# Will this change to a Trainium2 kernel pass its check?

The kernel runs 3 model parts in a row (unet, mamba780, pythia1b) on the 8 cores of one Trainium2 chip. It is written with Tile and Bass and kept as a source tree under src/, which a build step joins into one file. The check builds it, runs it in the instruction-level simulator with the race detector on, and compares the outputs with a reference. The source before the change passes.

## The change

~~~diff
--- a/src/common/arena.py
+++ b/src/common/arena.py
@@ -1,12 +1,12 @@
 from contextlib import contextmanager
 from src.common.kernel import BF, F32, P
-BASE, END = 16512, 229344
-SIZES = dict(CONST=8192, UW=33280, UG=23040, UA=19968, MO=9216, PK=49152, MA=27648, MW=29568, YT=7680, SPARE=4960)
+BASE, END = 16640, 229344
+SIZES = dict(CONST=8192, UW=33280, UG=23040, UA=19968, MO=9216, PK=49152, MA=27648, MW=29696, YT=7680, SPARE=4832)
 START, _at = {}, BASE
 for _name, _size in SIZES.items():
     START[_name] = _at
     _at += _size
-assert _at <= END, _at
+assert _at <= END and not any(x % 256 for x in START.values()), START
 def pack(region, byte, tensors):
     rows = []
     for name, shape, dtype in tensors:
--- a/src/common/exchange.py
+++ b/src/common/exchange.py
@@ -7,17 +7,17 @@
     return k.pool.remote_dma_broadcast_einops(dst, src, remote_sem=arrived, local_sem=local, rearrange=pattern)
 def arrival(k, n, piece):
     return k.sem(f"ag{n % 2}{piece}")
-def gather160(k, n, buf, col, wide, fold, cut, sem, value):
+def gather160(k, n, buf, wide, fold, cut, sem, value):
     width = wide.shape[1]
     js = width // 128
     local = k.sem("agl")
     def straight(piece, a, b):
-        to_all(k, buf[:, 0:8, col + a : col + b], wide[:, a:b], "R p t -> S p R t", arrival(k, n, piece), local)
+        to_all(k, buf[:, 0:8, a:b], wide[:, a:b], "R p t -> S p R t", arrival(k, n, piece), local)
     k.pool.wait_ge(sem, value - 1)
     straight("A", 0, cut)
     k.pool.wait_ge(sem, value)
     for h in range(2):
-        to_all(k, buf[:, 8 + h, col : col + width], fold[h : 32 * js : 2, :], "R (j c) t -> S (R c) (j t)", arrival(k, n, "F"), local, j=js)
+        to_all(k, buf[:, 8 + h, 0:width], fold[h : 32 * js : 2, :], "R (j c) t -> S (R c) (j t)", arrival(k, n, "F"), local, j=js)
     straight("B", cut, width)
 def engines(rank):
     mask = get_cc_xor_peer_info(rank, rank).peer_dma_mask
--- a/src/mamba/config.py
+++ b/src/mamba/config.py
@@ -6,7 +6,7 @@
 CHUNKS = 10
 EXTRA = 4
 FOLD = ((0, 10, 128), (1, 11, 96), (8, 12, 16), (9, 13, 16))
-Z, U, BC, DT, DT_END, WIDTH = 0, 384, 768, 1024, 1030, 1056
+Z, U, BC, WIDTH = 0, 384, 768, 1024
 EPS = 1e-5
 MASK = -(2.0**100)
 EIGHT = ("core_a", "core_b", "hbm")
--- a/src/mamba/plan.py
+++ b/src/mamba/plan.py
@@ -1,11 +1,11 @@
 from concourse import bass
 from src.common.arena import pack
 from src.common.kernel import BF, F32, P
-from src.mamba.config import BC, CH, CHUNKS, DT, DT_END, EXTRA, LAST, MINE, ROWS, U, WIDTH, Z
+from src.mamba.config import BC, CH, CHUNKS, EXTRA, HEADS, LAST, MINE, ROWS, U, WIDTH, Z
 from src.unet.plan import LOADS as UNET_LOADS
 KC = CHUNKS + EXTRA
 PLAN = pack("CONST", 4096, [("tri", (P, 128), F32), ("ones_f", (P, 128), F32), ("mask4", (P, 512), BF), ("mask_f", (P, 512), F32)])
-PLAN += pack("MW", 0, [("win", (P, KC, WIDTH), BF)])
+PLAN += pack("MW", 0, [("win", (P, KC, WIDTH), BF), ("wdt", (P, KC, HEADS), BF)])
 PLAN += pack("CONST", 1632, [("tri_bf", (P, 128), BF), ("dah", (P, 18), BF), ("dal", (P, 18), BF), ("gT24", (P, 3, 32), BF)])
 PLAN += pack("MO", 0, [("wor", (P, 3, CH), BF)])
 PLAN += pack("UG", 0, [("rx", (ROWS, 3, CH), BF), ("r24", (96, 2, CH), BF), ("link", (P, 384), BF), ("put2", (P, 2, 128), BF), ("pb", (P, 2, CH), BF),
@@ -45,7 +45,7 @@
         out += [_rows(win[:, :, at : at + n], src[0:1280]), _extra(win[:, :, at : at + n], src)]
     return out
 def dt_loads(k):
-    dst, src = k.sb["win"][:, :, DT:DT_END], k.ins["mamba780_w_dt"]
+    dst, src = k.sb["wdt"], k.ins["mamba780_w_dt"]
     return _rows(dst, src[0:1280]) + _extra(dst, src)
 def output_loads(k):
     by = k.ins["mamba780_w_o"].rearrange("(m p) n -> p m n", p=128)
--- a/src/mamba/prep.py
+++ b/src/mamba/prep.py
@@ -2,7 +2,7 @@
 from src.common.kernel import ALU, BF
 from src.common.stream import RING, TURN, ring
 from src.common.turn import columns as turned, turn
-from src.mamba.config import DT_END, FOLD, MASK
+from src.mamba.config import FOLD, MASK
 from src.mamba.plan import L_BC, L_BCX, L_U, L_UX, L_Z, L_ZX, vectors
 NVEC = 13
 def columns_begin(k):
@@ -59,12 +59,15 @@
     for i in (L_Z, L_ZX, L_U, L_UX, L_BC, L_BCX):
         v.wait_ge(ring(k, i), TURN * (i // RING + 1))
     for ch in range(10):
-        w = s["win"][:, ch, 0:DT_END]
+        w = s["win"][:, ch]
         v.tensor_scalar(w, w, s["gcol"][:, ch : ch + 1], None, ALU.mult).then_inc(k.sem("mp.w"), 1)
+    w = s["wdt"][:, 0:10]
+    v.tensor_tensor(w, w, s["gcol"][:, 0:10].unsqueeze(2).to_broadcast([128, 10, 6]), ALU.mult).then_inc(k.sem("mp.w"), 1)
 def repeats(k):
     s, v = k.sb, k.dve
-    v.wait_ge(k.sem("mp.w"), 10)
-    for ch, x, rows in FOLD:
-        w = s["win"][0:rows, ch, 0:DT_END]
-        v.scalar_tensor_tensor(w, s["win"][0:rows, x, 0:DT_END], s["gcol"][0:rows, x : x + 1], w, ALU.mult, ALU.add).then_inc(k.sem("mp.w"), 1)
+    v.wait_ge(k.sem("mp.w"), 11)
+    for name in ("win", "wdt"):
+        for ch, x, rows in FOLD:
+            w = s[name][0:rows, ch]
+            v.scalar_tensor_tensor(w, s[name][0:rows, x], s["gcol"][0:rows, x : x + 1], w, ALU.mult, ALU.add).then_inc(k.sem("mp.w"), 1)
 
--- a/src/mamba/proj.py
+++ b/src/mamba/proj.py
@@ -1,16 +1,16 @@
 from src.common.project import pieces, whole
-from src.mamba.config import BC, DT, DT_END, MINE, U, Z
+from src.mamba.config import BC, MINE, U, Z
 from src.mamba.norm import GATHER
 def first(k, banks):
     y, w = k.sb["yT"], k.sb["win"]
-    k.pe.wait_ge(k.sem("mp.w"), 14)
+    k.pe.wait_ge(k.sem("mp.w"), 19)
     pieces(k, GATHER, 48, 256, 384, [
         (bank, lambda ch, at=at: w[:, ch, at : at + 128], lambda ch, a, b: y[:, ch, a:b], k.sem("mj.pe")) for bank, at in zip(banks, (U, BC, BC + 128))])
 def dt(k, bank):
-    y, w = k.sb["yT"], k.sb["win"]
+    y, w = k.sb["yT"], k.sb["wdt"]
     k.pe.wait_ge(k.sem("un.y"), 4)
     for i in range(3):
-        whole(k, bank[:, 6 * i : 6 * i + 6], lambda ch: y[:, ch, 128 * i : 128 * i + 128], lambda ch: w[:, ch, DT:DT_END], k.sem("mj.pe"))
+        whole(k, bank[:, 6 * i : 6 * i + 6], lambda ch: y[:, ch, 128 * i : 128 * i + 128], lambda ch: w[:, ch], k.sem("mj.pe"))
 def channels(k, bank, at):
     whole(k, bank[:, 0:384], lambda ch: k.sb["win"][:, ch, at : at + 128], lambda ch: k.sb["yT"][:, ch], k.sem("mj.pe"))
 def gate(k, bank, i, sem, value):
--- a/src/pythia/plan.py
+++ b/src/pythia/plan.py
@@ -7,7 +7,7 @@
 PLAN += pack("MA", 0, [("kp", (P, TOK, HEAD), BF)])
 PLAN += pack("UW", 0, [("wup", (P, CHUNKS, 128 * UP), BF)])
 PLAN += [("wdown", (P, UP, 2048), BF, "MW", 0), ("pwo", (P, 2, 2048), BF, "MW", 32768)]
-PLAN += pack("SPARE", 3712, [("prow", (NROWS, 128), BF), ("pcol", (P, NROWS), F32), ("rot", (64, 64), BF)])
+PLAN += pack("SPARE", 3584, [("prow", (NROWS, 128), BF), ("pcol", (P, NROWS), F32), ("rot", (64, 64), BF)])
 PLAN += pack("UA", 1280, [("y2row", (TOK, 2048), BF)])
 PLAN += pack("UA", 6400, [
     ("xT", (P, CHUNKS, TOK), BF), ("ha", (P, CHUNKS, TOK), BF), ("hm", (P, CHUNKS, TOK), BF), ("pgain", (P, 4, CHUNKS, TOK), BF), ("pt1", (P, CHUNKS, TOK), BF),
--- a/src/schedule.py
+++ b/src/schedule.py
@@ -40,7 +40,7 @@
     prep.diagonals(k)
     warm(k, 18, k.ps[5])
     attention.run(k, p_prep.dmas)
-    conv.send(k, 3, "gB", 256)
+    conv.send(k, 3, "gB")
     prep.gains(k)
     prep.repeats(k)
     k.pe.wait_ge(k.sem("un.h"), 8)
--- a/src/unet/config.py
+++ b/src/unet/config.py
@@ -1,8 +1,8 @@
 POS, CH, HEADS, HEAD = 512, 1280, 20, 64
 MINE = CH // 8
 CHUNKS = 10
-PITCH, COL = 576, 32
-CUT = 272
+CUT = 256
+TAPS = (1, 0, 2)
 EIGHT, PAIRS = ("core_a", "core_b", "hbm"), ("core_a", "core_b")
 VECTORS = ("g_r1", "b_r1", "b_c1c", "time", "g_r2", "b_r2", "b_c2c", "g_at", "b_at", "b_o")
 G1, B1, S1, TIME, G2, B2, S2, GA, BA, BO, ZERO = range(11)
--- a/src/unet/conv.py
+++ b/src/unet/conv.py
@@ -2,34 +2,33 @@
 from src.common.groupnorm import DVE_STEPS, combine, moments, moments_both
 from src.common.kernel import ACT, ALU, BF
 from src.common.stream import RING, TURN, ring
-from src.unet.config import B1, B2, BA, CHUNKS, COL, CUT, G1, G2, GA, S1, S2, ZERO
+from src.unet.config import B1, B2, BA, CHUNKS, CUT, G1, G2, GA, POS, S1, S2, TAPS, ZERO
 from src.unet import load
 from src.unet.plan import L_C1, L_C2
 def convolve(k, c, w, first, g, wide, fold, between=None):
     pe, cv = k.pe, k.sem("un.cv")
     def taps(chunks, a, b, begin, end):
-        for j in range(3):
-            i = first + j
+        for n, j in enumerate(TAPS):
+            i, lo, hi = first + n, max(a, 1 - j), min(b, POS + 1 - j)
             pe.wait_ge(ring(k, i), TURN * (i // RING + 1))
             for ch in chunks:
-                at = COL - 1 + j
-                mm = pe.matmul(wide[:, a:b], w[:, ch, j, 0:128], g[:, ch, at + a : at + b], start=(begin and j + ch == 0),
-                               stop=(end and j == 2 and ch == 7), skip_group_check=True)
+                mm = pe.matmul(wide[:, lo:hi], w[:, ch, j, 0:128], g[:, ch, lo + j - 1 : hi + j - 1], start=(begin and n + ch == 0),
+                               stop=(end and n == 2 and ch == 7), skip_group_check=True)
         return mm
     pe.wait_ge(arrival(k, c, "A"), 16)
-    taps(range(8), 0, 256, True, False)
+    taps(range(8), 0, CUT - 1, True, False)
     pe.wait_ge(arrival(k, c, "F"), 32)
-    taps((8, 9), 0, 512, False, False)
+    taps((8, 9), 0, POS, False, False)
     pe.wait_ge(arrival(k, c, "B"), 16)
-    taps(range(8), 256, 512, False, True).then_inc(cv, 1)
+    taps(range(8), CUT - 1, POS, False, True).then_inc(cv, 1)
     if between:
         between(k)
-    for j in range(3):
+    for n, j in enumerate(TAPS):
         for ch in range(CHUNKS):
             for q in range(4):
-                at = COL - 1 + j + 128 * q
-                mm = pe.matmul(fold[32 * q : 32 * q + 32, 0:128], w[:, ch, j, 128:160], g[:, ch, at : at + 128],
-                               start=(j + ch == 0), stop=(j * CHUNKS + ch == 29), tile_position=(0, 32 * q))
+                lo, hi = max(128 * q, 1 - j), min(128 * q + 128, POS + 1 - j)
+                mm = pe.matmul(fold[32 * q : 32 * q + 32, lo - 128 * q : hi - 128 * q], w[:, ch, j, 128:160], g[:, ch, lo + j - 1 : hi + j - 1],
+                               start=(n + ch == 0), stop=(n == 2 and ch == CHUNKS - 1), tile_position=(0, 32 * q))
     mm.then_inc(cv, 1)
 def activate(k, n, src0, src1, func):
     s, a, h = k.sb, k.act, k.sem("un.h")
@@ -39,8 +38,8 @@
     a.activation(s["h0"][:], src0, func, bias=s["gn_bi"][:, 0:1], scale=s["gn_sc"][:, 0:1]).then_inc(h, 1)
     a.wait_ge(k.sem("gn.dv"), DVE_STEPS * n + 20)
     a.activation(s["h1"][:], src1, func, bias=s["gn_bi"][:, 1:2], scale=s["gn_sc"][:, 1:2]).then_inc(h, 1)
-def send(k, n, buf, cut):
-    gather160(k, n, k.sb[buf], COL, k.sb["h0"][:], k.sb["h1"], cut, k.sem("un.h"), 2 * n + 2)
+def send(k, n, buf):
+    gather160(k, n, k.sb[buf], k.sb["h0"][:], k.sb["h1"], CUT, k.sem("un.h"), 2 * n + 2)
 def block1(k):
     s, vec, v, a = k.sb, k.sb["vec"], k.dve, k.act
     wide, fold = k.ps[0][:].bitcast(BF)[:, 0:512], k.ps[1][:].bitcast(BF)[:, 0:128]
@@ -53,7 +52,7 @@
     a.copy(s["x0"][:], wide)
     a.copy(s["x1"][:], fold)
     activate(k, 0, wide, fold, ACT.Silu)
-    send(k, 0, "gA", CUT)
+    send(k, 0, "gA")
 def convolve1(k):
     convolve(k, 0, k.sb["wc1"], L_C1, k.sb["gA"], k.ps[4], k.ps[5], load.vectors)
 def block2(k):
@@ -65,7 +64,7 @@
         moments(k, 1, a, src, vec[:, S1])
     combine(k, 1, vec[:, G2], vec[:, B2], vec[:, S1])
     activate(k, 1, wide, fold, ACT.Silu)
-    send(k, 1, "gB", CUT)
+    send(k, 1, "gB")
 def convolve2(k):
     convolve(k, 1, k.sb["wc2"], L_C2, k.sb["gB"], k.ps[2], k.ps[3])
 def block3(k):
@@ -78,5 +77,5 @@
         moments(k, 2, a, s[out][:], vec[:, ZERO])
     combine(k, 2, vec[:, GA], vec[:, BA], vec[:, ZERO])
     activate(k, 2, s["xn0"][:], s["xn1"][:], ACT.Identity)
-    send(k, 2, "gA", 256)
+    send(k, 2, "gA")
 
--- a/src/unet/load.py
+++ b/src/unet/load.py
@@ -3,7 +3,7 @@
 from src.common.turn import columns, turn as turn_blocks
 from src.common.tables import SILU, load_table
 from src.common.consts import first_table
-from src.unet.config import COL, POS, S1, TIME, VECTORS, ZERO
+from src.unet.config import S1, TIME, VECTORS, ZERO
 NV = len(VECTORS)
 def dmas(k):
     s, ins, ld = k.sb, k.ins, k.sem("in.x")
@@ -43,9 +43,6 @@
     v.memset(s["neghalf"][:], -0.5)
     v.memset(s["warm"][:], 0.0)
     v.memset(s["vec"][:, ZERO, :], 0.0)
-    for g in ("gA", "gB"):
-        v.memset(s[g][:, :, COL - 1 : COL], 0.0)
-        v.memset(s[g][:, :, COL + POS : COL + POS + 1], 0.0)
     v.wait_ge(ld, 32)
     v.tensor_copy(s["eye_bf"][:], s["eye"][:]).then_inc(dv, 1)
     wide, fold, eye = k.ps[0][:].bitcast(BF), k.ps[1][:].bitcast(BF), s["eye_bf"]
--- a/src/unet/output.py
+++ b/src/unet/output.py
@@ -3,18 +3,18 @@
 from src.common.project import folded, pieces
 from src.common.turn import columns, turn
 from src.common.stream import RING, TURN, ring
-from src.unet.config import BO, COL, MINE
+from src.unet.config import BO, CUT, MINE
 from src.unet.plan import L_O
 def project(k):
     v, s, o, y, g, w, vec = k.dve, k.sb, k.sem("un.o"), k.sem("un.y"), k.sb["gB"], k.sb["wo"], k.sb["vec"]
     k.pe.wait_ge(ring(k, L_O), TURN * (L_O // RING + 1))
-    pieces(k, 3, 32, 256, 512, [(k.ps[2], lambda ch: w[:, ch, 0:128], lambda ch, a, b: g[:, ch, COL + a : COL + b], o)])
-    folded(k, k.ps[3], lambda ch: w[:, ch, 128:160], lambda ch, j: g[:, ch, COL + 128 * j : COL + 128 * j + 128], o)
+    pieces(k, 3, 32, CUT, 512, [(k.ps[2], lambda ch: w[:, ch, 0:128], lambda ch, a, b: g[:, ch, a:b], o)])
+    folded(k, k.ps[3], lambda ch: w[:, ch, 128:160], lambda ch, j: g[:, ch, 128 * j : 128 * j + 128], o)
     v.wait_ge(o, 1)
     v.scalar_tensor_tensor(s["x0"][:], k.ps[2][:], vec[:, BO, 0:1], s["xn0"][:], ALU.add, ALU.add).then_inc(y, 1)
     v.wait_ge(o, 2)
     v.scalar_tensor_tensor(s["x1"][:], k.ps[3][:, 0:128], vec[:, BO, 1:2], s["xn1"][:], ALU.add, ALU.add).then_inc(y, 1)
-    gather160(k, 4, s["yT"], 0, s["x0"][:, 0:384], s["x1"], 256, y, 2)
+    gather160(k, 4, s["yT"], s["x0"][:, 0:384], s["x1"], CUT, y, 2)
 def turn_rows(k):
     pe, v, s, o, y = k.pe, k.dve, k.sb, k.sem("un.o"), k.sem("un.y")
     bank = k.ps[0][:].bitcast(BF)
--- a/src/unet/plan.py
+++ b/src/unet/plan.py
@@ -1,6 +1,6 @@
 from concourse import bass
 from src.common.kernel import BF, F32, P
-from src.unet.config import CHUNKS, MINE, PITCH
+from src.unet.config import CHUNKS, MINE, POS, TAPS
 PLAN = [
     ("eye", (P, 128), F32, "CONST", 0),
     ("groups", (P, 512), BF, "CONST", 512),
@@ -13,8 +13,8 @@
     ("wk", (P, CHUNKS, 192), BF, "UW", 23040),
     ("wv", (P, CHUNKS, MINE), BF, "UW", 26880),
     ("wo", (P, CHUNKS, MINE), BF, "UW", 30080),
-    ("gA", (P, CHUNKS, PITCH), BF, "UG", 0),
-    ("gB", (P, CHUNKS, PITCH), BF, "UG", 11520),
+    ("gA", (P, CHUNKS, POS), BF, "UG", 0),
+    ("gB", (P, CHUNKS, POS), BF, "UG", 10240),
     ("xt", (P, 4, MINE), BF, "UA", 0),
     ("x0", (P, 512), BF, "UA", 1280),
     ("x1", (P, 128), BF, "UA", 2304),
@@ -62,7 +62,7 @@
 def loads(k):
     s, w = k.sb, {x: k.ins[f"unet_w_{x}"] for x in ("c1", "c2", "q", "k", "v", "o")}
     odd = k.rank(k.sp) % 2
-    out = [_rows(s[f"w{c}"][:, :, j], w[c][j]) for c in ("c1", "c2") for j in range(3)]
+    out = [_rows(s[f"w{c}"][:, :, j], w[c][j]) for c in ("c1", "c2") for j in TAPS]
     for x in "qk":
         out.append(_rows(s[f"w{x}"][:, :, 0:128], w[x][:, bass.ds(odd * 192, 128)]))
         out.append(_rows(s[f"w{x}"][:, :, 128:192], w[x][:, 128:192]))
--- a/src/unet/qkv.py
+++ b/src/unet/qkv.py
@@ -1,9 +1,8 @@
 from src.common.kernel import ACT, ALU
 from src.common.project import pieces, whole
 from src.common.stream import RING, TURN, ring
-from src.unet.config import CHUNKS, COL
+from src.unet.config import CHUNKS, CUT
 from src.unet.plan import L_K, L_KS, L_Q, L_QS, L_V, L_VS
-CUT = 256
 def loaded(k, i):
     k.pe.wait_ge(ring(k, i), TURN * (i // RING + 1))
 def query_key(k):
@@ -11,13 +10,13 @@
     loaded(k, L_Q)
     loaded(k, L_K)
     pieces(k, 2, 32, CUT, 512, [
-        (k.ps[bank], lambda ch, w=k.sb[name]: w[:, ch, 0:128], lambda ch, a, b: g[:, ch, COL + a : COL + b], k.sem(done))
+        (k.ps[bank], lambda ch, w=k.sb[name]: w[:, ch, 0:128], lambda ch, a, b: g[:, ch, a:b], k.sem(done))
         for bank, name, done in ((0, "wq", "un.q1"), (1, "wk", "un.k1"))])
 def shared_query(k):
     loaded(k, L_QS)
     for ch in range(CHUNKS):
         for half in range(2):
-            at = COL + 256 * half
+            at = 256 * half
             mm = k.pe.matmul(k.ps[3][64 * half : 64 * half + 64, 0:256], k.sb["wq"][:, ch, 128:192], k.sb["gA"][:, ch, at : at + 256],
                              start=(ch == 0), stop=(ch == 9), tile_position=(0, 64 * half))
     mm.then_inc(k.sem("un.q2"), 1)
@@ -25,7 +24,7 @@
     loaded(k, L_KS)
     for ch in range(CHUNKS):
         for half in (0, 64):
-            mm = k.pe.matmul(k.ps[2][half : half + 64, :], k.sb["wk"][:, ch, 128:192], k.sb["gA"][:, ch, COL : COL + 512],
+            mm = k.pe.matmul(k.ps[2][half : half + 64, :], k.sb["wk"][:, ch, 128:192], k.sb["gA"][:, ch],
                              start=(ch == 0), stop=(ch == 9), tile_position=(0, half))
     mm.then_inc(k.sem("un.k2"), 1)
 def value(k, blocks):
@@ -34,7 +33,7 @@
     loaded(k, L_VS)
     for t in blocks:
         at = 160 * (t % 3)
-        whole(k, k.ps[4 + t // 3][:, at : at + 160], lambda ch: g[:, ch, COL + 128 * t : COL + 128 * t + 128], lambda ch: w[:, ch, :], k.sem("un.v"))
+        whole(k, k.ps[4 + t // 3][:, at : at + 160], lambda ch: g[:, ch, 128 * t : 128 * t + 128], lambda ch: w[:, ch, :], k.sem("un.v"))
 def evacuate(k, act_gap):
     s, a, v, qa, qd = k.sb, k.act, k.dve, k.sem("un.qa"), k.sem("un.qd")
     a.wait_ge(k.sem("in.dv"), 9)
~~~

## Review

The change repacks the SBUF regions, drops the padded pitch of gA and gB, splits the dt weights out of win, and raises mp.w counts. What does src/unet/plan.py place in UG, UA and UW, and which loads write wc1 and wc2?

~~~text
$ cat -n src/unet/plan.py | sed -n '1,76p'
1	from concourse import bass
2	from src.common.kernel import BF, F32, P
3	from src.unet.config import CHUNKS, MINE, PITCH
4	PLAN = [
5	    ("eye", (P, 128), F32, "CONST", 0),
6	    ("groups", (P, 512), BF, "CONST", 512),
7	    ("groups_f", (P, 512), F32, "UA", 14944),
8	    ("eye_bf", (P, 128), BF, "CONST", 2560),
9	    ("ones_bf", (P, 128), BF, "CONST", 2816),
10	    ("wc1", (P, CHUNKS, 3, MINE), BF, "UW", 0),
11	    ("wc2", (P, CHUNKS, 3, MINE), BF, "UW", 9600),
12	    ("wq", (P, CHUNKS, 192), BF, "UW", 19200),
13	    ("wk", (P, CHUNKS, 192), BF, "UW", 23040),
14	    ("wv", (P, CHUNKS, MINE), BF, "UW", 26880),
15	    ("wo", (P, CHUNKS, MINE), BF, "UW", 30080),
16	    ("gA", (P, CHUNKS, PITCH), BF, "UG", 0),
17	    ("gB", (P, CHUNKS, PITCH), BF, "UG", 11520),
18	    ("xt", (P, 4, MINE), BF, "UA", 0),
19	    ("x0", (P, 512), BF, "UA", 1280),
20	    ("x1", (P, 128), BF, "UA", 2304),
21	    ("xn0", (P, 512), F32, "UA", 2560),
22	    ("xn1", (P, 128), F32, "UA", 4608),
23	    ("h0", (P, 512), BF, "UA", 5120),
24	    ("h1", (P, 128), BF, "UA", 6144),
25	    ("vrow", (16, MINE), BF, "UA", 6400),
26	    ("vrow4", (16, 128), BF, "UA", 6720),
27	    ("vec", (P, 11, 2), F32, "UA", 6976),
28	    ("gn_st", (P, 12), F32, "UA", 7072),
29	    ("gn_mv", (P, 4), F32, "UA", 7136),
30	    ("gn_gm", (P, 4), F32, "UA", 7168),
31	    ("gn_hi", (P, 4), BF, "CONST", 1536),
32	    ("gn_lo", (P, 4), BF, "CONST", 1568),
33	    ("gn_ms", (P, 2), F32, "CONST", 1600),
34	    ("gn_sc", (P, 2), F32, "UA", 7200),
35	    ("gn_bi", (P, 2), F32, "UA", 7232),
36	    ("brow", (4, 128), BF, "UA", 7264),
37	    ("brv", (1, MINE), BF, "UA", 7520),
38	    ("bcol", (P, 4), F32, "UA", 7840),
39	    ("bvb", (P, MINE), F32, "UA", 7872),
40	    ("q0", (P, 512), BF, "UA", 8512),
41	    ("k0", (P, 512), BF, "UA", 9536),
42	    ("qs", (P, 256), BF, "UA", 10560),
43	    ("ks", (P, 512), BF, "UA", 11072),
44	    ("v0", (P, 4, MINE), BF, "UA", 12096),
45	    ("negm", (P, 3, 4), BF, "UA", 13376),
46	    ("mrow", (P, 512), BF, "UA", 13408),
47	    ("mrowc", (P, 256), BF, "UA", 14432),
48	    ("rec0", (P, 512), F32, "UA", 14944),
49	    ("rec1", (P, 128), F32, "UA", 16992),
50	    ("inv64", (P, 128), BF, "CONST", 3072),
51	    ("warm", (P, 512), BF, "MA", 26496),
52	    ("neghalf", (P, 128), F32, "CONST", 3456),
53	    ("pt", (P, 2, 4, 512), BF, "UG", 0),
54	    ("ptc", (P, 4, 512), BF, "MA", 12288),
55	    ("yT", (P, CHUNKS, 384), BF, "YT", 0),
56	]
57	L_C1, L_C2, L_Q, L_QS, L_K, L_KS, L_V, L_VS, L_O = 0, 3, 6, 7, 8, 9, 10, 11, 12
58	LOADS = 13
59	def _rows(dst, src):
60	    by = src.rearrange("(r q) n -> r q n", q=160)
61	    return [(dst[:, 0:8], src.rearrange("(r q) n -> q r n", q=160)[0:128])] + [(dst[:, 8 + h], by[:, 128 + h : 160 : 2]) for h in range(2)]
62	def loads(k):
63	    s, w = k.sb, {x: k.ins[f"unet_w_{x}"] for x in ("c1", "c2", "q", "k", "v", "o")}
64	    odd = k.rank(k.sp) % 2
65	    out = [_rows(s[f"w{c}"][:, :, j], w[c][j]) for c in ("c1", "c2") for j in range(3)]
66	    for x in "qk":
67	        out.append(_rows(s[f"w{x}"][:, :, 0:128], w[x][:, bass.ds(odd * 192, 128)]))
68	        out.append(_rows(s[f"w{x}"][:, :, 128:192], w[x][:, 128:192]))
69	    out.append(_rows(s["wv"][:, :, 0:128], w["v"][:, bass.ds(odd * 192, 128)]))
70	    out.append(_rows(s["wv"][:, :, 128:160], w["v"][:, bass.ds(odd * 32 + 128, 32)]))
71	    by = w["o"].rearrange("(k q) n -> q k n", q=320)
72	    last = w["o"].rearrange("(k q) n -> k q n", q=320)[:, 128:192].rearrange("k (x h) n -> k x (h n)", h=2)
73	    wo = s["wo"]
74	    out.append([(wo[:, 0:8:2], by[0:128]), (wo[:, 1:8:2], by[192:320]), (wo[:, 8:10].rearrange("p h n -> p (h n)"), last)])
75	    assert len(out) == LOADS
76	    return out
~~~

The diff also changes src/mamba/plan.py. What does that file place in MW, CONST, MO, UG and other regions, and which of its loads write win and the dt columns?

~~~text
$ cat -n src/mamba/plan.py | sed -n '1,64p'
1	from concourse import bass
2	from src.common.arena import pack
3	from src.common.kernel import BF, F32, P
4	from src.mamba.config import BC, CH, CHUNKS, DT, DT_END, EXTRA, LAST, MINE, ROWS, U, WIDTH, Z
5	from src.unet.plan import LOADS as UNET_LOADS
6	KC = CHUNKS + EXTRA
7	PLAN = pack("CONST", 4096, [("tri", (P, 128), F32), ("ones_f", (P, 128), F32), ("mask4", (P, 512), BF), ("mask_f", (P, 512), F32)])
8	PLAN += pack("MW", 0, [("win", (P, KC, WIDTH), BF)])
9	PLAN += pack("CONST", 1632, [("tri_bf", (P, 128), BF), ("dah", (P, 18), BF), ("dal", (P, 18), BF), ("gT24", (P, 3, 32), BF)])
10	PLAN += pack("MO", 0, [("wor", (P, 3, CH), BF)])
11	PLAN += pack("UG", 0, [("rx", (ROWS, 3, CH), BF), ("r24", (96, 2, CH), BF), ("link", (P, 384), BF), ("put2", (P, 2, 128), BF), ("pb", (P, 2, CH), BF),
12	                       ("ssg24", (LAST, 8), F32), ("ssg", (P, 8, 3), F32)])
13	PLAN += pack("UG", 9216, [("yb", (P, 3, 512), BF)])
14	PLAN += pack("UG", 15360, [("p24", (96, 512), BF)])
15	PLAN += pack("MA", 7680, [("rb", (P, 3, CH), BF)])
16	PLAN += pack("UA", 6400, [
17	    ("E", (P, 18, 128), BF), ("vald", (P, 3, MINE), BF), ("vald2", (P, 2, MINE), BF), ("S1", (P, MINE), BF), ("S2", (P, MINE), BF),
18	    ("ysum", (P, 2, MINE), F32)])
19	PLAN += pack("UA", 19456, [("wcol", (P, 10), BF), ("pick", (P, 80), BF)])
20	PLAN += pack("UA", 2560, [("xrow", (LAST, CH), BF), ("xres", (P, 12, LAST), BF)])
21	PLAN += pack("MA", 0, [("sq", (P, CHUNKS, 384), BF)])
22	PLAN += pack("MA", 0, [("sz", (P, 3, MINE), BF), ("mg", (P, 3, MINE), BF), ("gT", (P, 3, 384), BF), ("sqj", (P, MINE), BF)])
23	PLAN += pack("MA", 7680, [("Rb", (P, 384), F32), ("uS", (P, 5, 392), BF), ("valT", (P, 3, 384), BF), ("putT", (P, 384), BF), ("getT", (P, 384), BF)])
24	PLAN += pack("MA", 16992, [
25	    ("dg", (P, 20, 128), BF), ("dskip", (P, 3, 128), BF), ("mvrow", (17, 128), BF), ("trow", (4, 640), BF), ("brow3", (1, 18), BF),
26	    ("gcol", (P, 17), F32), ("tapc", (P, 20), F32), ("b18", (P, 18), F32), ("skc", (P, 3), F32), ("rst", (P, 3), F32),
27	    ("dx", (P, 18), F32), ("dl", (P, 18), F32), ("dt", (P, 18), F32), ("da", (P, 18), F32), ("na", (P, 6), F32), ("nrl", (P, 18), F32),
28	    ("tot", (P, 18), F32), ("er", (P, 18), F32), ("de", (P, 18), F32), ("et", (P, 18), F32), ("ssq", (P, 3), F32),
29	    ("rs", (P, 3), F32), ("rs24", (24, 1), F32), ("pickx", (P, 80), F32)])
30	PLAN += pack("UG", 12288, [("pb2", (P, CH), BF)])
31	FIRST = UNET_LOADS
32	L_Z, L_ZX, L_U, L_UX, L_BC, L_BCX, L_KP, L_O = range(FIRST, FIRST + 8)
33	LOADS = FIRST + 8
34	def _rows(dst, src):
35	    by = src.rearrange("(r q) n -> r q n", q=160)
36	    return [(dst[:, 0:8], src.rearrange("(r q) n -> q r n", q=160)[0:128])] + [(dst[:, 8 + h], by[:, 128 + h : 160 : 2]) for h in range(2)]
37	def _extra(dst, src):
38	    last = src[1408:1440].rearrange("(c h) n -> c h n", h=2)
39	    return [(dst[:, 10], src[1280:1408]), (dst[0:96, 11], src[1440:1536]), (dst[0:16, 12:14], last)]
40	def loads(k):
41	    win, w = k.sb["win"], {x: k.ins[f"mamba780_w_{x}"] for x in "zu"}
42	    mine = w["u"][:, bass.ds(k.rank(k.sp) * MINE, MINE)]
43	    out = []
44	    for at, n, src in ((Z, MINE, w["z"]), (U, MINE, mine), (BC, 256, w["u"][:, 3072:3328])):
45	        out += [_rows(win[:, :, at : at + n], src[0:1280]), _extra(win[:, :, at : at + n], src)]
46	    return out
47	def dt_loads(k):
48	    dst, src = k.sb["win"][:, :, DT:DT_END], k.ins["mamba780_w_dt"]
49	    return _rows(dst, src[0:1280]) + _extra(dst, src)
50	def output_loads(k):
51	    by = k.ins["mamba780_w_o"].rearrange("(m p) n -> p m n", p=128)
52	    return [[(k.sb["wor"][:, m], by[:, m]) for m in range(3)]]
53	def vectors(k):
54	    s, ins = k.sb, {x: k.ins[f"mamba780_{x}"] for x in ("g_a", "taps", "dt_bias", "a_log", "skip", "g_o")}
55	    g, r = ins["g_a"], s["mvrow"]
56	    by = g[0:1280].rearrange("(r q) -> r q", q=160)
57	    out = [(r[0:8, :], by[:, 0:128], False)]
58	    out += [(r[8 + h : 9 + h, :].rearrange("o (r c) -> o r c", r=8), by[:, 128 + h : 160 : 2].unsqueeze(0), True) for h in range(2)]
59	    out += [(r[10:11, :], g[1280:1408].unsqueeze(0), False), (r[11:12, 0:96], g[1440:1536].unsqueeze(0), False)]
60	    out += [(r[12 + h : 13 + h, 0:16], g[1408 + h : 1440 : 2].unsqueeze(0), True) for h in range(2)]
61	    out += [(r[14:17, :], ins["g_o"].rearrange("(m p) -> m p", p=128), False)]
62	    mine = ins["taps"][:, bass.ds(k.rank(k.act) * MINE, MINE)]
63	    out += [(s["trow"][:, 0:384], mine, False), (s["trow"][:, 384:640], ins["taps"][:, 3072:3328], False)]
64	    return out + [(s["brow3"][:, 6 * i : 6 * i + 6], ins[x].unsqueeze(0), False) for i, x in enumerate(("dt_bias", "a_log", "skip"))]
~~~

In which order does src/schedule.py issue the gathers, the convolutions and the mamba preparation?

~~~text
$ cat -n src/schedule.py | sed -n '1,80p'
1	from src.common import arena, stream
2	from src.common.exchange import GAIN, PIECES, arrival, on_rank0_wait, sends_done
3	from src.common.kernel import BF
4	from src.common.warm import warm
5	from src.common.tables import EXP, GELU, SILU, SQRT, load_table
6	from src.mamba import conv as m_conv, decay, gate, norm, output as m_output, plan as mamba, prep, proj, rows, ssd
7	from src.pythia import attention as p_attention, ffn, norm as p_norm, output as p_output, plan as pythia, prep as p_prep, qkv as p_qkv
8	from src.unet import attention, conv, load, output, plan as unet
9	def after_gather(k, n):
10	    k.sp.wait_ge(arrival(k, n, "B"), 16 * (n // 2 + 1))
11	def unet_layer(k):
12	    load.dmas(k)
13	    weights = unet.loads(k)
14	    stream.issue(k, 0, weights[0 : unet.L_C2])
15	    load.turn(k)
16	    prep.columns_begin(k)
17	    prep.masks(k)
18	    conv.block1(k)
19	    load.late_dmas(k)
20	    k.act.wait_ge(arrival(k, 0, "B"), 16)
21	    prep.dmas(k)
22	    warm(k, 22, k.ps[7])
23	    conv.convolve1(k)
24	    after_gather(k, 0)
25	    stream.issue(k, unet.L_C2, weights[unet.L_C2 : unet.L_QS])
26	    conv.block2(k)
27	    after_gather(k, 1)
28	    stream.issue(k, unet.L_QS, weights[unet.L_QS :])
29	    warm(k, 20, k.ps[0])
30	    conv.convolve2(k)
31	    k.pool.wait_ge(arrival(k, 1, "B"), 16)
32	    stream.issue_by_pool(k, "w.qkv", pythia.attention(k, "q"))
33	    conv.block3(k)
34	    after_gather(k, 2)
35	    stream.issue(k, mamba.L_Z, mamba.loads(k))
36	    stream.issue(k, pythia.L_KP, pythia.early(k))
37	    k.pool.wait_ge(arrival(k, 2, "B"), 32)
38	    stream.issue_by_pool(k, "w.dt", mamba.dt_loads(k))
39	    prep.columns(k, k.ps[7])
40	    prep.diagonals(k)
41	    warm(k, 18, k.ps[5])
42	    attention.run(k, p_prep.dmas)
43	    conv.send(k, 3, "gB", 256)
44	    prep.gains(k)
45	    prep.repeats(k)
46	    k.pe.wait_ge(k.sem("un.h"), 8)
47	    warm(k, 14, k.ps[5])
48	    after_gather(k, 3)
49	    stream.issue(k, mamba.L_O, mamba.output_loads(k))
50	    output.project(k)
51	    p_prep.columns(k, k.ps[5])
52	    p_prep.keys(k, (k.ps[0], k.ps[1]), k.ps[7])
53	def mamba_stream(k, y0):
54	    after_gather(k, 4)
55	    output.own_rows(k, y0)
56	    stream.issue(k, pythia.L_VP, pythia.values(k))
57	    stream.issue(k, pythia.L_UP0, pythia.up(k, 0))
58	    stream.issue(k, pythia.L_UP1, pythia.up(k, 1))
59	def mamba_layer(k, y0):
60	    b = k.ps
61	    k.pe.wait_ge(k.sem("pk.ac"), 6)
62	    output.turn_rows(k)
63	    norm.squares(k)
64	    proj.first(k, (b[3], b[1], b[2]))
65	    proj.dt(k, b[0])
66	    norm.sums(k, b[7])
67	    proj.channels(k, b[4], 512)
68	    decay.steps(k, b[0])
69	    proj.channels(k, b[5], 640)
70	    decay.cumulate(k, b[0])
71	    decay.fades(k, 0, b[7])
72	    norm.spread(k, b[6])
73	    m_conv.pad(k)
74	    decay.fades(k, 1, b[0])
75	    for x in (2, 0, 1, 3, 4):
76	        m_conv.scale(k, x)
77	    decay.fades(k, 2, b[7])
78	    m_conv.taps(k, 0)
79	    decay.fades(k, 3, b[0])
80	    m_conv.taps(k, 1)
~~~

The diff moves gB down from UG 11520 to 10240, so link, put2, pb, yb and rx must be judged against a live gB; other hazards are mp.w counts, the wdown span, PSUM start and stop, and lost zero columns. Which lines use the UG tiles?

~~~text
$ grep -rnE '"(rx|r24|link|put2|pb|ssg24|ssg|yb|p24|pb2|pt|gA|gB)"' src
src/mamba/output.py:44:    a.copy(s["p24"][:], bank[0:96, :]).then_inc(k.sem("mo.p24"), 1)
src/mamba/output.py:47:    to_all(k, s["ssg24"][:].unsqueeze(2), s["ssq"][128 - LAST : 128, 2:3], "R p i -> S p R i", here, sent)
src/mamba/output.py:50:        to_all(k, s["r24"][:, :, 512 * n : 512 * n + 512], s["p24"][32 * n : 32 * n + LAST, :], "R (h a) c -> S (R a) h c", here, sent, h=2)
src/mamba/output.py:53:    scale(k, k.sb["rs"][:], k.sb["ssg"][:].rearrange("p r i -> p i r"), k.sem("mr.dv"), 2, k.sem("mr.pool"))
src/mamba/output.py:59:            mm = pe.matmul(bank[:, LAST * ch : LAST * ch + LAST], s["r24"][:, h, 128 * ch : 128 * ch + 128], s["pick"][0:96, 32 + 24 * h : 56 + 24 * h],
src/mamba/output.py:63:    v.tensor_reduce(s["rs24"][:], s["ssg24"][:], AXIS.X, ALU.add).then_inc(dv, 1)
src/mamba/rows.py:7:    deal(k, s["rx"][:, :, 0:1280], s["xt"][:, 0:3], "R (S a) i c -> S a i (R c)", k.sem("mr.x"), k.sem("mg.l"))
src/mamba/rows.py:10:    k.pool.tensor_copy(k.sb["rx"][:, :, 1280:CH], k.sb["rx"][:, :, 0:256]).then_inc(k.sem("mr.dup"), 1)
src/mamba/rows.py:14:    to_all(k, s["ssg"][:], s["ssq"][:], "R p i -> S p R i", k.sem("mr.s"), k.sem("mg.l"))
src/mamba/rows.py:30:    dst = s["pb"][:, j] if j < 2 else s["pb2"][:]
src/mamba/rows.py:46:    for lhs, src in ((s["pick"][:, 0:32], s["rb"]), (s["eye_bf"][0:ROWS, 0:32], s["rx"])):
src/mamba/rows.py:48:            mm = pe.matmul(bank[32 * n : 32 * n + 32, :], lhs, src[:, i, 512 * n : 512 * n + 512], start=(src is s["rb"]), stop=(src is s["rx"]),
src/mamba/rows.py:52:    a.copy(s["yb"][0:96, i], bank[0:96, :]).then_inc(k.sem("mr.y"), 1)
src/mamba/rows.py:56:        return [(out[r, :, 512 * n : 512 * n + 512], k.sb["yb"][32 * n : 32 * n + ROWS, BLOCKS[j]]) for n in range(3)]
src/mamba/plan.py:11:PLAN += pack("UG", 0, [("rx", (ROWS, 3, CH), BF), ("r24", (96, 2, CH), BF), ("link", (P, 384), BF), ("put2", (P, 2, 128), BF), ("pb", (P, 2, CH), BF),
src/mamba/plan.py:12:                       ("ssg24", (LAST, 8), F32), ("ssg", (P, 8, 3), F32)])
src/mamba/plan.py:13:PLAN += pack("UG", 9216, [("yb", (P, 3, 512), BF)])
src/mamba/plan.py:14:PLAN += pack("UG", 15360, [("p24", (96, 512), BF)])
src/mamba/plan.py:30:PLAN += pack("UG", 12288, [("pb2", (P, CH), BF)])
src/mamba/ssd.py:15:    a.copy(s["link"][:], bank[:, 0:384]).then_inc(k.sem("ms.ac"), 1)
src/mamba/ssd.py:20:        v.tensor_tensor(e, e, s["link"][:, 128 * c : 128 * c + 128].unsqueeze(1).to_broadcast([128, HEADS, 128]), ALU.mult).then_inc(k.sem("ms.dv"), 1)
src/mamba/ssd.py:38:    a.copy(s["put2"][:].rearrange("p c n -> p (c n)"), b5[:, 512:768]).then_inc(k.sem("ms.ac"), 1)
src/mamba/ssd.py:53:        pe.matmul(bank[:, 0:MINE], s["put2"][:, c], s["vald2"][:, c]).then_inc(sp, 1)
src/schedule.py:43:    conv.send(k, 3, "gB", 256)
src/unet/output.py:9:    v, s, o, y, g, w, vec = k.dve, k.sb, k.sem("un.o"), k.sem("un.y"), k.sb["gB"], k.sb["wo"], k.sb["vec"]
src/unet/plan.py:16:    ("gA", (P, CHUNKS, PITCH), BF, "UG", 0),
src/unet/plan.py:17:    ("gB", (P, CHUNKS, PITCH), BF, "UG", 11520),
src/unet/plan.py:53:    ("pt", (P, 2, 4, 512), BF, "UG", 0),
src/unet/conv.py:56:    send(k, 0, "gA", CUT)
src/unet/conv.py:58:    convolve(k, 0, k.sb["wc1"], L_C1, k.sb["gA"], k.ps[4], k.ps[5], load.vectors)
src/unet/conv.py:68:    send(k, 1, "gB", CUT)
src/unet/conv.py:70:    convolve(k, 1, k.sb["wc2"], L_C2, k.sb["gB"], k.ps[2], k.ps[3])
src/unet/conv.py:81:    send(k, 2, "gA", 256)
src/unet/attention.py:62:        a.activation(s["pt"][:, i, rt], k.ps[b][:], ACT.Exp).then_inc(ex, 1)
src/unet/attention.py:83:            mm = k.pe.matmul(k.ps[bank][64 * head : 64 * head + 64, :], val, k.sb["pt"][:, head, rt], start=(rt == 0), stop=(rt == 3),
src/unet/load.py:46:    for g in ("gA", "gB"):
src/unet/qkv.py:10:    g = k.sb["gA"]
src/unet/qkv.py:21:            mm = k.pe.matmul(k.ps[3][64 * half : 64 * half + 64, 0:256], k.sb["wq"][:, ch, 128:192], k.sb["gA"][:, ch, at : at + 256],
src/unet/qkv.py:28:            mm = k.pe.matmul(k.ps[2][half : half + 64, :], k.sb["wk"][:, ch, 128:192], k.sb["gA"][:, ch, COL : COL + 512],
src/unet/qkv.py:32:    g, w = k.sb["gA"], k.sb["wv"]
~~~

The mp.w counts are still open. What do the gains, the repeats and their waits in src/mamba/prep.py do?

~~~text
$ cat -n src/mamba/prep.py | sed -n '1,69p'
1	from src.common.consts import pick_table, second_table
2	from src.common.kernel import ALU, BF
3	from src.common.stream import RING, TURN, ring
4	from src.common.turn import columns as turned, turn
5	from src.mamba.config import DT_END, FOLD, MASK
6	from src.mamba.plan import L_BC, L_BCX, L_U, L_UX, L_Z, L_ZX, vectors
7	NVEC = 13
8	def columns_begin(k):
9	    k.dve.memset(k.sb["prow"][:], 0.0)
10	    k.dve.memset(k.sb["mvrow"][:], 0.0).then_inc(k.sem("mp.dv"), 1)
11	def dmas(k):
12	    ld = k.sem("mp.ld")
13	    table = k.nc.inline_tensor(second_table(), name="second_table")
14	    pick = k.nc.inline_tensor(pick_table(), name="pick_table")
15	    k.act.wait_ge(k.sem("mp.dv"), 1)
16	    for dst, src, slow in vectors(k):
17	        k.act.dma_start(out=dst, in_=src, allow_slow_non_contiguous=slow).then_inc(ld, 16)
18	    k.act.dma_start(out=k.sb["tri"][:], in_=table[:, :]).then_inc(ld, 16)
19	    k.act.dma_start(out=k.sb["pickx"][:], in_=pick[:, :]).then_inc(ld, 16)
20	def masks(k):
21	    k.pool.memset(k.sb["ones_f"][:], 1.0)
22	    m = k.sb["mask_f"][:].rearrange("p (i t) -> p i t", i=4)
23	    k.pool.memset(m, 0.0).then_inc(k.sem("mp.pool"), 1)
24	    k.pool.wait_ge(k.sem("mp.pool"), 1)
25	    k.pool.affine_select(m, m, pattern=[[0, 4], [1, 128]], compare_op=ALU.is_ge, fill=MASK, base=0, channel_multiplier=-1).then_inc(k.sem("mp.pool"), 1)
26	def columns(k, bank):
27	    s, pe, v, tp, dv = k.sb, k.pe, k.dve, k.sem("mp.pe"), k.sem("mp.dv")
28	    b = bank[:].bitcast(BF)
29	    pe.wait_ge(k.sem("mp.ld"), 16 * (NVEC + 2))
30	    turn(k, [(b[:, 0:17], s["mvrow"][:]), *zip(turned(b[:, 32:52], 5, 4), turned(s["trow"][:], 5))])
31	    pe.matmul(bank[:, 64:82], s["ones_bf"][0:1, :], s["brow3"][:]).then_inc(tp, 1)
32	    v.memset(s["wcol"][:], 1.0)
33	    v.wait_ge(tp, 1)
34	    v.wait_ge(k.sem("mp.pool"), 2)
35	    v.tensor_copy(s["mask4"][:], s["mask_f"][:]).then_inc(dv, 1)
36	    v.tensor_copy(s["gcol"][:], b[:, 0:17]).then_inc(dv, 1)
37	    v.tensor_copy(s["tapc"][:], b[:, 32:52]).then_inc(dv, 1)
38	    v.tensor_copy(s["b18"][:], bank[:, 64:82]).then_inc(dv, 1)
39	    v.wait_ge(dv, 5)
40	    v.tensor_copy(s["skc"][0:64, :], s["b18"][0:64, 12:18:2])
41	    v.tensor_copy(s["skc"][64:128, :], s["b18"][64:128, 13:18:2]).then_inc(dv, 1)
42	    v.wait_ge(dv, 6)
43	    v.memset(s["wcol"][:, 0:1], 2.0)
44	    v.memset(s["wcol"][0:96, 1:2], 2.0)
45	    v.memset(s["wcol"][0:16, 8:10], 2.0)
46	    v.tensor_copy(s["tri_bf"][:], s["tri"][:])
47	    v.tensor_copy(s["pick"][:], s["pickx"][:]).then_inc(dv, 1)
48	def diagonals(k):
49	    s, v = k.sb, k.dve
50	    v.wait_ge(k.sem("mp.dv"), 7)
51	    for i in range(20):
52	        v.tensor_scalar(s["dg"][:, i], s["eye_bf"][:], s["tapc"][:, i : i + 1], None, ALU.mult)
53	    for m in range(3):
54	        mm = v.tensor_scalar(s["dskip"][:, m], s["eye_bf"][:], s["skc"][:, m : m + 1], None, ALU.mult)
55	    mm.then_inc(k.sem("mp.dv"), 1)
56	def gains(k):
57	    s, v = k.sb, k.dve
58	    v.wait_ge(k.sem("w.dt"), 16 * 6)
59	    for i in (L_Z, L_ZX, L_U, L_UX, L_BC, L_BCX):
60	        v.wait_ge(ring(k, i), TURN * (i // RING + 1))
61	    for ch in range(10):
62	        w = s["win"][:, ch, 0:DT_END]
63	        v.tensor_scalar(w, w, s["gcol"][:, ch : ch + 1], None, ALU.mult).then_inc(k.sem("mp.w"), 1)
64	def repeats(k):
65	    s, v = k.sb, k.dve
66	    v.wait_ge(k.sem("mp.w"), 10)
67	    for ch, x, rows in FOLD:
68	        w = s["win"][0:rows, ch, 0:DT_END]
69	        v.scalar_tensor_tensor(w, s["win"][0:rows, x, 0:DT_END], s["gcol"][0:rows, x : x + 1], w, ALU.mult, ALU.add).then_inc(k.sem("mp.w"), 1)
~~~

The width CH enters the UG offsets. What values does src/mamba/config.py give CH, ROWS and MINE?

~~~text
$ cat -n src/mamba/config.py | sed -n '1,15p'
1	POS, BLOCKS, CH, INNER, STATE = 384, 3, 1536, 3072, 128
2	HEADS, HEAD = 6, 64
3	MINE = HEADS * HEAD
4	LAST = 24
5	ROWS = 16
6	CHUNKS = 10
7	EXTRA = 4
8	FOLD = ((0, 10, 128), (1, 11, 96), (8, 12, 16), (9, 13, 16))
9	Z, U, BC, DT, DT_END, WIDTH = 0, 384, 768, 1024, 1030, 1056
10	EPS = 1e-5
11	MASK = -(2.0**100)
12	EIGHT = ("core_a", "core_b", "hbm")
13	SHARD = {f"mamba780_{x}": (None, EIGHT) for x in ("w_z", "w_dt")}
14	SHARD |= {"mamba780_w_o": (EIGHT, None)}
15	SHARD |= {f"mamba780_{x}": (EIGHT,) for x in ("dt_bias", "a_log", "skip", "g_o")}
~~~

CH 1536 puts rx at UG 0 to 9216 and r24 from 9216; prep.py makes 10 plus 1 plus 8 increments, 19, the new wait. New risk: fold matmuls drop a column of an open group. The arena keeps END 229344 and now fills it to the last byte. Which docs lines describe matmul start and stop, PSUM zeroing, small DMA writes, or the usable SBUF size?

~~~text
$ grep -rnE 'skip_group|pending|start=|zero region|2 ?KB|read-modify|RMW|512 B|usable|229|reserved' docs
(library or docs, not printed)
~~~

The plan shows pt at UG 0, over gA. In src/unet/attention.py, what orders the exponentials that write pt against the matmuls that read gA?

~~~text
$ cat -n src/unet/attention.py | sed -n '1,80p'
1	from src.common.exchange import PIECES
2	from src.common.kernel import ACT, ALU, AXIS
3	from src.common.tables import EXP_LN, load_table
4	from src.unet import qkv
5	RING = ((6, 7), (0, 1))
6	TURNED = ((2, 3), (4, 5))
7	def score(k, t):
8	    pe, s = k.pe, k.sb
9	    lo, hi = (k.ps[b] for b in RING[t % 2])
10	    q, key, at = (s["q0"], s["k0"], 128 * t) if t < 4 else (s["qs"], s["ks"], 128 * (t - 4))
11	    if t == 0:
12	        pe.wait_ge(k.sem("un.qa"), 1)
13	        pe.wait_ge(k.sem("un.qd"), 1)
14	    elif t == 4:
15	        pe.wait_ge(k.sem("un.qa"), 2)
16	        pe.wait_ge(k.sem("un.qd"), 2)
17	    if t >= 2:
18	        pe.wait_ge(k.sem("un.mx"), 2 * t - 2)
19	    if t == 5:
20	        pe.wait_ge(k.sem("un.ex"), 1)
21	    pe.matmul(lo[:], q[0:64, at : at + 128], key[0:64, :])
22	    pe.matmul(hi[:], q[64:128, at : at + 128], key[64:128, :]).then_inc(k.sem("un.sc"), 1)
23	def maximum(k, t):
24	    v = k.dve
25	    v.wait_ge(k.sem("un.sc"), t + 1)
26	    for i, bank in enumerate(RING[t % 2]):
27	        head, col = (i, t) if t < 4 else (2, t - 4 + 2 * i)
28	        v.tensor_reduce(k.sb["negm"][:, head, col : col + 1], k.ps[bank][:], AXIS.X, ALU.max, negate=True).then_inc(k.sem("un.mx"), 1)
29	def spread(k, bank, base, head, cols):
30	    for i, col in enumerate(cols):
31	        lhs = k.sb["negm"][:, head, col : col + 1].to_broadcast([128, 64])
32	        mm = k.pe.matmul(bank[base : base + 64, 128 * i : 128 * i + 128], lhs, k.sb["eye_bf"][:], tile_position=(0, base))
33	    return mm
34	def minus_max(k, bank, rows, value):
35	    k.pe.wait_ge(k.sem("un.mx"), value)
36	    for base, head, cols in rows:
37	        mm = spread(k, bank, base, head, cols)
38	    mm.then_inc(k.sem("un.st"), 1)
39	def scores_t(k, bank, cols, base, key, q, mrow):
40	    rows = slice(base, base + 64)
41	    k.pe.matmul(bank[:, cols], key[rows], q[rows], start=True, stop=False)
42	    return k.pe.matmul(bank[:, cols], k.sb["inv64"][rows], mrow[rows], start=False, stop=True)
43	def own(k, rt):
44	    pe, a, s, ex = k.pe, k.act, k.sb, k.sem("un.ex")
45	    if rt == 0:
46	        pe.wait_ge(ex, 1)
47	        pe.wait_ge(k.sem("un.qa"), 2)
48	        pe.wait_ge(k.sem("un.qd"), 2)
49	    elif rt == 1:
50	        pe.wait_ge(k.sem("un.qd"), 3)
51	    else:
52	        pe.wait_ge(ex, 2 * rt - 1)
53	    r = slice(128 * rt, 128 * rt + 128)
54	    for i, b in enumerate(TURNED[rt % 2]):
55	        mm = scores_t(k, k.ps[b], slice(0, 512), 64 * i, s["k0"][:, r], s["q0"][:], s["mrow"][:])
56	    mm.then_inc(k.sem("un.st"), 1)
57	    if rt == 3:
58	        a.wait_ge(k.sem("un.st"), 5)
59	        a.copy(s["mrowc"][:], k.ps[6][:, 0:256]).then_inc(ex, 1)
60	    a.wait_ge(k.sem("un.st"), 2 + rt if rt < 3 else 6)
61	    for i, b in enumerate(TURNED[rt % 2]):
62	        a.activation(s["pt"][:, i, rt], k.ps[b][:], ACT.Exp).then_inc(ex, 1)
63	def shared(k, pair):
64	    pe, a, s, ex = k.pe, k.act, k.sb, k.sem("un.ex")
65	    pe.wait_ge(ex, 8 if pair == 0 else 10)
66	    for rt in range(2):
67	        for half in range(2):
68	            r = slice(256 * pair + 128 * rt, 256 * pair + 128 * rt + 128)
69	            bank, cols = k.ps[TURNED[pair][half]], slice(256 * rt, 256 * rt + 256)
70	            mm = scores_t(k, bank, cols, 64 * half, s["ks"][:, r], s["qs"][:], s["mrowc"][:])
71	    mm.then_inc(k.sem("un.st"), 1)
72	    a.wait_ge(k.sem("un.st"), 7 + pair)
73	    for half in range(2):
74	        src = k.ps[TURNED[pair][half]][:].rearrange("p (r t) -> p r t", r=2)
75	        a.activation(s["ptc"][:, 2 * pair : 2 * pair + 2, 256 * half : 256 * half + 256], src, ACT.Exp).then_inc(ex, 1)
76	def mix_own(k, rt):
77	    k.pe.wait_ge(k.sem("un.ex"), 2 * rt + 3 if rt < 3 else 10)
78	    if rt == 0:
79	        k.pe.wait_ge(k.sem("un.mx"), 12)
80	    for bank in (0, 1):
~~~

The grep showed pt written at line 62 and read at line 83 of src/unet/attention.py. In what order does the rest of that file run value, shared query and key, and the exponentials?

~~~text
$ cat -n src/unet/attention.py | sed -n '81,142p'
81	        for head in range(2):
82	            val = k.sb["ones_bf"][:, 0:64] if bank else k.sb["v0"][:, rt, 64 * head : 64 * head + 64]
83	            mm = k.pe.matmul(k.ps[bank][64 * head : 64 * head + 64, :], val, k.sb["pt"][:, head, rt], start=(rt == 0), stop=(rt == 3),
84	                             tile_position=(0, 64 * head))
85	    if rt == 3:
86	        mm.then_inc(k.sem("un.st"), 1)
87	def mix_shared(k):
88	    k.pe.wait_ge(k.sem("un.ex"), 14)
89	    for rt in range(4):
90	        for bank, val in ((6, k.sb["v0"][:, rt, 128:160]), (7, k.sb["ones_bf"][:, 0:32])):
91	            for j in range(4):
92	                mm = k.pe.matmul(k.ps[bank][32 * j : 32 * j + 32, 0:128], val, k.sb["ptc"][:, rt, 128 * j : 128 * j + 128],
93	                                 start=(rt == 0), stop=(rt == 3), tile_position=(0, 32 * j))
94	    mm.then_inc(k.sem("un.st"), 1)
95	def normalize(k, i):
96	    a, v, s = k.act, k.dve, k.sb
97	    rec, mixed, sums, h = (("rec0", k.ps[0][:], k.ps[1][:], "h0"), ("rec1", k.ps[6][:, 0:128], k.ps[7][:, 0:128], "h1"))[i]
98	    ln = k.sem("un.ln")
99	    a.wait_ge(k.sem("un.st"), 9 + i)
100	    a.activation(s[rec][:], sums, ACT.Ln).then_inc(ln, 1)
101	    a.wait_ge(ln, 1 + i)
102	    a.activation(s[rec][:], s[rec][:], ACT.Exp, scale=-1.0).then_inc(k.sem("un.nm"), 1)
103	    v.wait_ge(k.sem("un.nm"), 1 + i)
104	    if i == 0:
105	        v.wait_ge(k.sem("agl"), PIECES * 3)
106	    v.tensor_tensor(s[h][:], mixed, s[rec][:], ALU.mult).then_inc(k.sem("un.h"), 1)
107	def run(k, act_gap):
108	    load_table(k, EXP_LN)
109	    qkv.query_key(k)
110	    qkv.shared_query(k)
111	    qkv.evacuate(k, act_gap)
112	    score(k, 0)
113	    score(k, 1)
114	    qkv.shared_key(k)
115	    score(k, 2)
116	    qkv.value(k, (0, 1))
117	    score(k, 3)
118	    qkv.value(k, (2, 3))
119	    for t in range(4):
120	        maximum(k, t)
121	    qkv.evacuate_value(k)
122	    score(k, 4)
123	    minus_max(k, k.ps[0], ((0, 0, range(4)), (64, 1, range(4))), 8)
124	    k.act.wait_ge(k.sem("un.st"), 1)
125	    k.act.copy(k.sb["mrow"][:], k.ps[0][:]).then_inc(k.sem("un.ex"), 1)
126	    own(k, 0)
127	    own(k, 1)
128	    score(k, 5)
129	    maximum(k, 4)
130	    maximum(k, 5)
131	    own(k, 2)
132	    minus_max(k, k.ps[6], ((0, 2, (0, 1)), (64, 2, (2, 3))), 12)
133	    own(k, 3)
134	    mix_own(k, 0)
135	    mix_own(k, 1)
136	    shared(k, 0)
137	    mix_own(k, 2)
138	    shared(k, 1)
139	    mix_own(k, 3)
140	    normalize(k, 0)
141	    mix_shared(k)
142	    normalize(k, 1)
~~~

Line 124 to 125 of attention.py put the copy of mrow behind un.st 1, which follows value(2, 3) on the PE, so pt stays after gA. The docs grep pointed to memories/01-sbuf.md line 288. What bytes does that page list as reserved in a partition?

~~~text
$ cat -n docs/trainium-docs/memories/01-sbuf.md | sed -n '262,310p'
(library or docs, not printed)
~~~

The SBUF page subtracts 16 KiB, 97 B and 32 B from 224 KiB, which leaves 212863 bytes, and the regions' sum of 212704 fits in that. The page does not say where the 32 B lie, so it does not confirm END by itself. The rule of has_written was found in the docs grep at memories/02-psum.md lines 13, 14 and 105. What does the page say of accumulation over partial column ranges and of stop?

~~~text
$ cat -n docs/trainium-docs/memories/02-psum.md | sed -n '95,150p'
(library or docs, not printed)
~~~

The PSUM page says bits clear per bank and quadrant, and that the simulator needs stop to close a group. Does closing go per zero region or per column, as column 511 needs?

~~~text
$ grep -rnE '(close|open|pending|unclosed|unfinished)[a-z]* (the |an? |matmul )?(accumulation )?group|group (is|was|stays|still|check)|without .?stop|stop=True|group per|skip_group|partial.*group' docs/trainium-docs/memories/02-psum.md
(library or docs, not printed)
~~~

The result answers that a group is open per bank and quadrant, not per column, and stop closes it; so column 511, left out by the last tap, does no harm. Not read: how the simulator treats neighbouring 12-byte DMA writes into wdt, and the code of the lib for unsqueeze with a broadcast. Both stay open, at low weight. What does the check return?

## Verdict

1. gA and gB lose their padding, gB moves to UG 10240, dt weights become wdt, regions move.
2. Taps: order 1, 0, 2 matches the load order. Piece A writes outputs 0 to 254 and reads at most column 255; piece B writes 255 to 511. The edge taps skip the absent neighbour, replacing the zero columns.
3. PSUM: the full-width tap comes first, so each column is overwritten before it is added to. Groups close per bank and quadrant, so the narrower last tap closes them.
4. UG: rx ends at 9216, below gB. pt ends at 8192; its exponentials follow un.ex 1, behind un.st 1, issued on the PE after value(2, 3).
5. Arena: the sizes still sum to 212704, and 16640 plus that is 229344, which is END. pwo ends at MW 40960, where prow begins (29696 + 7680 + 3584).
6. mp.w: 10 + 1 increments before repeats waits for 11, then 8 more, so the wait for 19 covers all of them. All come from DVE. The w.dt wait for 96 stays at six loads.
7. Weighing most: the group check in fold, which passes by step 3. Open but likely harmless: adjacent small DMA writes in wdt, and the broadcast of gcol.

Forecast: passes.

## The check

~~~text
tile_stack_unet_mamba780_pythia1b.py: 39 modules, 1825 lines
Relative error of output 0 in the simulator: 2.766e-03
Relative error of output 1 in the simulator: 4.698e-03
Relative error of output 2 in the simulator: 5.477e-03
1 passed
~~~

## What the pass rests on

The check passed with errors of 2.766e-03, 4.698e-03 and 5.477e-03, which does not show why. CUT is now 256 instead of 272, so the split of the outputs at CUT - 1 is what keeps the right tap inside piece A. Does the check fail when the split moves to CUT, and by which message?

In src/unet/conv.py the first eight chunks are convolved after the wait for piece A, which brings columns 0 to 255. Stopping the outputs at CUT - 1, exclusive, keeps the tap j = 2 at column 255 or lower. With the split at CUT, output 255 reads column 256, which belongs to piece B, while the wait for B comes later. The outputs still get each term once, so what is taken away is just the order of that read after the remote write.

~~~diff
--- a/src/unet/conv.py
+++ b/src/unet/conv.py
@@ -16,11 +16,11 @@
                                stop=(end and n == 2 and ch == 7), skip_group_check=True)
         return mm
     pe.wait_ge(arrival(k, c, "A"), 16)
-    taps(range(8), 0, CUT - 1, True, False)
+    taps(range(8), 0, CUT, True, False)
     pe.wait_ge(arrival(k, c, "F"), 32)
     taps((8, 9), 0, POS, False, False)
     pe.wait_ge(arrival(k, c, "B"), 16)
-    taps(range(8), CUT - 1, POS, False, True).then_inc(cv, 1)
+    taps(range(8), CUT, POS, False, True).then_inc(cv, 1)
     if between:
         between(k)
     for n, j in enumerate(TAPS):
~~~

The run should fail in convolve at the matmul of tap j = 2 over piece A: likely a data race on gA column 256 against the remote write of piece B, or else an uninitialized read there.

~~~text
tile_stack_unet_mamba780_pythia1b.py: 39 modules, 1825 lines
E   concourse.bass_interp.WorkerRaceCondition: Worker process crashed during simulation: 1 (exit code 1), 5 (exit code 1)
E   Worker 1 raised bass_rust.RaceCondition: Multi-core race on timed_kernel/gA_105: prior op issued by core 0, current op issued by core 0 (detected on core 0)
E   READ(timed_kernel/gA_105) without proper synchronization with prior op WRITE(timed_kernel/gA_105) that updates ag0B to 2, but this READ only waited on ag0B >= 0.
E   Prior Instruction I-360 :  PL RemoteDMABroadcastHostgenTriggerAnt out=[dt.bfloat16@timed_kernel/gA_105_set+256:[[5120, 128], [512, 8], [1, 256]]] in=[dt.bfloat16@timed_kernel/h0_112_set+256:[[512, 128], [1, 256]]] contiguous_bytes=512 remote_sem=119 remote_sem_name=ag0B local_sem_update=SyncUpdate(sync_type='semaphore', id=116, ant_name='agl', update_mode='sem-add-imm', update_value=16, update_reg=None) src_stride_d=0 src_stride_i=262144 src_stride_j=0 dst_stride_s=1024 dst_stride_i=262144 dst_stride_j=0 dim_i=128 dim_j=1 dst_shared=False cce=0 cce_dtype=0 replica_group_size=8 port_peer_only=False  layer=timed_kernel
E   Current Instruction I-438 :  PE Matmult wait:S[w2]>=48 out=[dt.float32@bank4_set:[[512, 128], [1, 256]]] in=[dt.bfloat16@timed_kernel/gA_105_set+1:[[5120, 128], [1, 256]], dt.bfloat16@timed_kernel/wc1_99_set+320:[[4800, 128], [1, 128]]] start_tensor_calc=False stop_tensor_calc=False tile_size=(128, 128) tile_position=(0, 0)  layer=timed_kernel
E   Prior WRITE AP: PhysicalAccessPattern(ap=[[5120, 128], [1, 256]], offset=256, dtype=dt.bfloat16, dynamic_ap_info=None, memref='timed_kernel/gA_105', memsetref='timed_kernel/gA_105_set', shape_register=None, bass_ap=None)
E   Current READ AP: PhysicalAccessPattern(ap=[[5120, 128], [1, 256]], offset=1, dtype=dt.bfloat16, dynamic_ap_info=None, memref='timed_kernel/gA_105', memsetref='timed_kernel/gA_105_set', shape_register=None, bass_ap=None)
E   Shadow view of prior WRITE:103
E   Shadow view of current READ:172
E   Prior Instruction Traceback:
E     File "test_sim_stack_unet_mamba780_pythia1b.py", line 1161, in test_tile_stack_unet_mamba780_pythia1b
E       _rtest()
E     File "test_sim_stack_unet_mamba780_pythia1b.py", line 867, in test_tile_stack_unet_mamba780_pythia1b
E       _ret = tile_stack_unet_mamba780_pythia1b_kernel(tc, ins, outs)
E     File "src/main.py:9, in tile_stack_unet_mamba780_pythia1b_kernel
E       schedule__run(common_kernel__Kernel(tc, ins, outs))
E     File "src/schedule.py:193, in schedule__run
E       schedule__unet_layer(k)
E     File "src/schedule.py:18, in schedule__unet_layer
E       unet_conv__block1(k)
E     File "src/unet/conv.py:55, in unet_conv__block1
E       unet_conv__send(k, 0, "gA")
E     File "src/unet/conv.py:42, in unet_conv__send
E       common_exchange__gather160(k, n, k.sb[buf], k.sb["h0"][:], k.sb["h1"], unet_config__CUT, k.sem("un.h"), 2 * n + 2)
E     File "src/common/exchange.py:21, in common_exchange__gather160
E       straight("B", cut, width)
E     File "src/common/exchange.py:15, in straight
E       common_exchange__to_all(k, buf[:, 0:8, a:b], wide[:, a:b], "R p t -> S p R t", common_exchange__arrival(k, n, piece), local)
E     File "src/common/exchange.py:5, in common_exchange__to_all
E       return k.pool.remote_dma_broadcast_einops(dst, src, remote_sem=arrived, local_sem=local, repeat=pattern, sizes=sizes or None)
E     File "concourse/bass.py", line 830, in remote_dma_broadcast_einops
E   Current Instruction Traceback:
E     File "test_sim_stack_unet_mamba780_pythia1b.py", line 1161, in test_tile_stack_unet_mamba780_pythia1b
E       _rtest()
E     File "test_sim_stack_unet_mamba780_pythia1b.py", line 867, in test_tile_stack_unet_mamba780_pythia1b
E       _ret = tile_stack_unet_mamba780_pythia1b_kernel(tc, ins, outs)
E     File "src/main.py:9, in tile_stack_unet_mamba780_pythia1b_kernel
E       schedule__run(common_kernel__Kernel(tc, ins, outs))
E     File "src/schedule.py:193, in schedule__run
...
E     File "src/unet/conv.py:15, in taps
E       mm = pe.matmul(wide[:, lo:hi], w[:, ch, j, 0:128], g[:, ch, lo + j - 1 : hi + j - 1], start=(begin and n + ch == 0),
E   caused by RuntimeError: in instruction I-438: OpDebugInfo(OpDebugInfoData { op_name: None, tensorizer_id: None, filename: Some("tile_stack_unet_mamba780_pythia1b.py"), lineno: Some(1513), bass_funcname: Some("unet_conv__convolve.<locals>.taps"), kernel_name: Some("test_tile_stack_unet_mamba780_pythia1b:timed_kernel"), 
E   (The other workers' errors are in this exception's `raised`, and on stderr.)
1 failed
~~~

## Why

In src/unet/conv.py, `convolve` starts chunks 0 to 7 after the wait for piece A, which now brings their columns 0 to 255. With the outputs split at CUT - 1, tap j = 2 over these chunks stops at column 255 until the wait for piece B. The run with the split at CUT bears this out: a matmul read gA columns 1 to 256, and the detector raised RaceCondition against the broadcast of columns 256 to 511, which updates ag0B, while the read had waited only on ag0B >= 0. The runs do not isolate the moved gB, wdt, the mp.w counts or the tap order. In the version that passed, the matmuls over chunks 0 to 7 ahead of the wait for piece B kept to columns that piece A carried; the run where one reached column 256 failed.

Read before the verdict: src/unet/plan.py:1-76, src/mamba/plan.py:1-64, src/schedule.py:1-80, src/mamba/prep.py:1-69, src/mamba/config.py:1-15, src/unet/attention.py:1-80, src/unet/attention.py:81-142, docs/trainium-docs/memories/01-sbuf.md:262-310, docs/trainium-docs/memories/02-psum.md:95-150.
